# Will this change to a Trainium2 kernel pass its check?

The kernel runs 3 model parts in a row (ditxl, bertb, codegen350) on the 8 cores of one Trainium2 chip. It is written with Tile and Bass and kept as a source tree under src/, which a build step joins into one file. The check builds it, runs it in the instruction-level simulator with the race detector on, and compares the outputs with a reference. The source before the change passes.

## The change

~~~diff
--- a/src/ditxl/gates.py
+++ b/src/ditxl/gates.py
@@ -1,25 +1,19 @@
-from concourse import mybir
 from src.ditxl.config import CHUNK, MY_T
-ALU = mybir.AluOpType
 GATES = ((18, "dgate2"), (45, "dgate5"))
-def pool(c):
-    g, a, s = c.pool, c.a, c.s
-    g.wait_ge(s.m_dve, 6)
-    for f in range(6):
-        for i in range(3):
-            k = GATES[f // 3][0] + 3 * (f % 3) + i
-            t = g.tensor_scalar(a["dg_rep"][:, 3 * f + i, :], a["ones_b"][:, 0:MY_T], a["dmod"][:, k : k + 1], None, op0=ALU.mult)
-        t.then_inc(s.g_pool, 1)
+def dve(c):
+    c.dve.drain()
+    c.dve.tensor_copy(c.a["dmod_b"][:], c.a["dmod"][:]).then_inc(c.s.m_dve, 1)
 def pe(c, banks):
-    c.pe.wait_ge(c.s.const, 3)
+    c.pe.wait_ge(c.s.m_dve, 7)
     c.pe.wait_ge(c.s.v_dve, 4)
     for f in range(6):
-        c.pe.wait_ge(c.s.g_pool, f + 1)
         if f >= len(banks):
             c.pe.wait_ge(c.s.g_act, f + 1 - len(banks))
         ps = c.a.bank(banks[f % len(banks)])
         for i in range(3):
-            last = c.pe.matmul(ps[0:MY_T, 128 * i : 128 * i + 128], c.a["dg_rep"][:, 3 * f + i, :], c.a["id_b"][:], start=True, stop=True)
+            k = GATES[f // 3][0] + 3 * (f % 3) + i
+            column = c.a["dmod_b"][:, k : k + 1].to_broadcast([128, MY_T])
+            last = c.pe.matmul(ps[0:MY_T, 128 * i : 128 * i + 128], column, c.a["id_b"][:], start=True, stop=True)
         last.then_inc(c.s.g_pe, 1)
 def act(c, banks):
     for f in range(6):
--- a/src/ditxl/layer.py
+++ b/src/ditxl/layer.py
@@ -28,9 +28,7 @@
     mod.second_send(c)
     qkv.value_pool(c)
     attn.mix_send(c, 0)
-    gates.pool(c)
     attn.mix_send(c, 1)
-    proj.pool_residual(c)
     mlp.pad(c)
     proj.pool_rstd(c)
     proj.send(c)
@@ -43,7 +41,7 @@
     ln1.columns_pe(c)
     steps(c, ATTN_PE, {"Q": qkv.pair_pe, "V": qkv.value_pe, "S": attn.scores_pe, "T": attn.turn_pe, "M": mod.second_pe, "X": attn.mix_pe})
     warm(c, 8, c.a["dw_qkv"][:, 0, :, :].rearrange("p w e -> p (w e)"))
-    gates.pe(c, (6, 7))
+    gates.pe(c, (6, 7, 0))
     proj.pe(c)
     mlp.up_pe(c)
     steps(c, MLP, {"D": mlp.down_pe, "U": mlp.sum_pe})
@@ -53,7 +51,7 @@
         ln1.tile_act(c, n)
     ln1.columns_out(c, (2, 5, 8), True)
     steps(c, ATTN_ACT, {"Q": qkv.pair_out, "V": qkv.value_out, "E": attn.exp_act})
-    gates.act(c, (6, 7))
+    gates.act(c, (6, 7, 0))
     proj.act(c)
     preload(c, AF.Gelu_apprx_tanh)
     mlp.up_act(c)
@@ -72,6 +70,7 @@
     table = {"Q": qkv.pair_out, "S": attn.max_dve, "T": attn.turn_dve, "M": mod.second_dve, "X": attn.mix_dve}
     table["N"] = lambda c: mod.total(c, 18, 54, "dmod_all2", c.s.rx_mod2)
     steps(c, ATTN_DVE, table)
+    gates.dve(c)
     proj.dve(c)
     steps(c, MLP, {"D": lambda c, i: mlp.down_out(c, i, 0), "U": mlp.sum_dve})
 
--- a/src/ditxl/loads.py
+++ b/src/ditxl/loads.py
@@ -44,7 +44,7 @@
     pid = c.sp.partition_id()
     load("own1", a["dx_own"][0:48, :], x["ditxl_x"][bass.ds(pid * 48 + HALF, 48), :])
     load("own0", a["dx_own"][48:96, :], x["ditxl_x"][bass.ds(pid * 48, 48), :])
-    load("bo", a["dbo"][:], x["ditxl_b_o"][:].partition_broadcast(MY_T))
+    load("bo", a["dbo"][:], x["ditxl_b_o"][:].partition_broadcast(1))
     load("bd", a["dbd"][:], x["ditxl_b_down"][:].partition_broadcast(MY_T))
     issue_parts(c, AT, "w_up", 3, a["dw_up"][:], x["ditxl_w_up"][:, :].rearrange("(k p) c -> p k c", p=128))
     wd = x["ditxl_w_down"]
--- a/src/ditxl/plan.py
+++ b/src/ditxl/plan.py
@@ -10,15 +10,15 @@
         [("dqk", (72, 2, 2, T), BF), ("dv", (128, 6, 2, E + 1), BF), ("dpT", (128, 2, 6, T), BF), ("dp", (128, 4, T), BF)],
         [("dh2_all", (128, 8, KT * MY_T), BF), ("dhidT", (128, 5, T), BF), ("dsend", (128, 6, D), BF)],
     ],
-    "kt": [[("dg_rep", (128, 18, MY_T), BF), ("dgap", (128, 576), BF),
+    "kt": [[("dgap", (128, 2304), BF),
             ("dgate2", (MY_T, D), F32), ("dgate5", (MY_T, D), F32), ("dx1", (MY_T, D), F32)]],
     "act": [[
         ("dy", (MY_T, D), BF),
         ("dcond", (128, 2), BF), ("dtanh", (128, 2), F32), ("dsilu", (128, 2), BF),
-        ("dmod_part", (128, 54), F32), ("dmod_all", (128, 8, 18), F32), ("dmod_all2", (128, 8, 36), F32), ("dmod", (128, 54), F32),
+        ("dmod_part", (128, 54), F32), ("dmod_all", (128, 8, 18), F32), ("dmod_all2", (128, 8, 36), F32), ("dmod", (128, 54), F32), ("dmod_b", (128, 54), BF),
         ("dst", (128, 6, 18), F32), ("dmv", (128, 6, 2), F32), ("drstd", (128, 6), F32), ("dnb", (128, 6), F32), ("dbq", (72, 2), F32),
         ("dnmax", (128, 12), F32), ("drinv", (MY_T, 16), F32), ("dbv", (128, MY_E), BF),
-        ("dx_own", (MY_T, D), BF), ("dbo", (MY_T, D), BF), ("dbd", (MY_T, D), BF),
+        ("dx_own", (MY_T, D), BF), ("dbo", (1, D), BF), ("dbd", (MY_T, D), BF),
         ("dxn2", (MY_T, D), BF), ("dmix", (MY_T, 8, MY_E), BF), ("dmix_all", (MY_T, 8, MY_E), BF),
         ("dmixT", (128, KT * MY_T), BF), ("dh2T", (128, KT * MY_T), BF),
         ("dtmp", (MY_T, CHUNK), F32),
--- a/src/ditxl/proj.py
+++ b/src/ditxl/proj.py
@@ -21,14 +21,15 @@
     for i, ks in enumerate(HALVES):
         transposes(c.nc, turned(c, 4 + i, ks), [mix[:, 128 * k : 128 * k + 128] for k in ks], a["id_b"]).then_inc(s.p_pe, 1)
     c.pe.wait_ge(s.s_exp, 12)
-    for n in names("wo", 3):
+    for n in (*names("wo", 3), "bo"):
         c.pe.wait_ge(*landed(c, AT[n]))
     for n in range(3):
         for k in range(KT):
             if n == 0 and k in (0, 5):
                 c.pe.wait_ge(s.p_act if k else s.p_dve, 1)
-            last = c.pe.matmul(a.bank(1 + n)[0:MY_T, 0:CHUNK], a["dmixT"][:, tile(k)], a["dw_o"][:, k, at(n)], start=k == 0, stop=k == KT - 1)
-        last.then_inc(s.p_pe, 1)
+            c.pe.matmul(a.bank(1 + n)[0:MY_T, 0:CHUNK], a["dmixT"][:, tile(k)], a["dw_o"][:, k, at(n)], start=k == 0, stop=False)
+        bias = a["dbo"][:, at(n)]
+        c.pe.matmul(a.bank(1 + n)[0:MY_T, 0:CHUNK], a["ones_b"][0:1, 0:MY_T], bias, start=False, stop=True).then_inc(s.p_pe, 1)
     c.pe.wait_ge(s.g_act, 6)
     for n in range(3):
         c.pe.wait_ge(s.p_dve, 3 + n)
@@ -49,13 +50,6 @@
         else:
             last = c.dve.tensor_scalar(a["dh2T"][:, tile(k)], piece_bank(c, n)[:, tile(i)], gain, bias, op0=ALU.mult, op1=ALU.add)
     last.then_inc(c.s.p_act if n == 1 else c.s.p_dve, 1)
-def pool_residual(c):
-    c.pool.wait_ge(c.s.g_act, 3)
-    for n in ("bo", "own1", "own0"):
-        c.pool.wait_ge(*landed(c, AT[n]))
-    c.pool.tensor_tensor(c.a["dx1"][:], c.a["dgate2"][:], c.a["dbo"][:], ALU.mult)
-    c.pool.drain()
-    c.pool.tensor_tensor(c.a["dx1"][:], c.a["dx1"][:], c.a["dx_own"][:], ALU.add).then_inc(c.s.p_pool, 1)
 def pool_rstd(c):
     c.pool.wait_ge(c.s.p_dve, 2)
     norms.rstd(c, c.a["drstd"][0:MY_T, 0:1], c.a["dmv"][0:MY_T, 0, 1:2], EPS).then_inc(c.s.p_pool, 1)
@@ -63,18 +57,20 @@
     a, s, v = c.a, c.s, c.dve
     v.wait_ge(s.p_pe, 1)
     v.tensor_copy(a["dmixT"][:, 0 : 5 * MY_T], turned(c, 4, HALVES[0])).then_inc(s.p_dve, 1)
-    v.wait_ge(s.p_pool, 1)
+    v.wait_ge(s.g_act, 3)
+    for n in ("own1", "own0"):
+        v.wait_ge(*landed(c, AT[n]))
     st, mv = a["dst"][0:MY_T, 0, :], a["dmv"][0:MY_T, 0, :]
     for n in range(3):
         v.wait_ge(s.p_pe, 3 + n)
         v.tensor_tensor(a["dtmp"][:], a.bank(1 + n)[0:MY_T, 0:CHUNK], a["dgate2"][:, at(n)], ALU.mult)
         v.drain()
-        v.tensor_tensor(a["dx1"][:, at(n)], a["dtmp"][:], a["dx1"][:, at(n)], ALU.add)
+        v.tensor_tensor(a["dx1"][:, at(n)], a["dtmp"][:], a["dx_own"][:, at(n)], ALU.add)
         v.drain()
         v.bn_stats(st[:, 6 * n : 6 * n + 6], a["dx1"][:, at(n)])
     v.drain()
     v.bn_aggr(mv, st).then_inc(s.p_dve, 1)
-    v.wait_ge(s.p_pool, 2)
+    v.wait_ge(s.p_pool, 1)
     for n in range(3):
         norms.shift_scale(c.nc, a["dxn2"][:, at(n)], a["dx1"][:, at(n)], mv[:, 0:1], a["drstd"][0:MY_T, 0:1]).then_inc(s.p_dve, 1)
     piece_out(c, 0)
~~~

## Review

The diff moves the gate broadcast from a pool copy to a matmul whose first operand is a broadcast column, and gives gates.pe and gates.act a third bank, 0. The hunk of gates.py stops at the head of act. How do the unchanged act lines pick their bank, and which counts do they wait for?

~~~text
$ cat -n src/ditxl/gates.py | sed -n '1,40p'
1	from concourse import mybir
2	from src.ditxl.config import CHUNK, MY_T
3	ALU = mybir.AluOpType
4	GATES = ((18, "dgate2"), (45, "dgate5"))
5	def pool(c):
6	    g, a, s = c.pool, c.a, c.s
7	    g.wait_ge(s.m_dve, 6)
8	    for f in range(6):
9	        for i in range(3):
10	            k = GATES[f // 3][0] + 3 * (f % 3) + i
11	            t = g.tensor_scalar(a["dg_rep"][:, 3 * f + i, :], a["ones_b"][:, 0:MY_T], a["dmod"][:, k : k + 1], None, op0=ALU.mult)
12	        t.then_inc(s.g_pool, 1)
13	def pe(c, banks):
14	    c.pe.wait_ge(c.s.const, 3)
15	    c.pe.wait_ge(c.s.v_dve, 4)
16	    for f in range(6):
17	        c.pe.wait_ge(c.s.g_pool, f + 1)
18	        if f >= len(banks):
19	            c.pe.wait_ge(c.s.g_act, f + 1 - len(banks))
20	        ps = c.a.bank(banks[f % len(banks)])
21	        for i in range(3):
22	            last = c.pe.matmul(ps[0:MY_T, 128 * i : 128 * i + 128], c.a["dg_rep"][:, 3 * f + i, :], c.a["id_b"][:], start=True, stop=True)
23	        last.then_inc(c.s.g_pe, 1)
24	def act(c, banks):
25	    for f in range(6):
26	        c.act.wait_ge(c.s.g_pe, f + 1)
27	        out = c.a[GATES[f // 3][1]][:, CHUNK * (f % 3) : CHUNK * (f % 3) + CHUNK]
28	        c.act.copy(out, c.a.bank(banks[f % len(banks)])[0:MY_T, 0:CHUNK]).then_inc(c.s.g_act, 1)
~~~

In gates.py lines 24 to 28 act waits for g_pe of f + 1 and picks banks[f % len(banks)], the same rule as pe, so both sides follow the tuple. Hazards so far: bank 0 may have another user, the tile dgap in the kt group of plan.py is resized, and the m_dve count of 7 may be met early. From the plan.py hunk: what lies in each group, and where do dg_rep and dgap sit?

~~~text
$ cat -n src/ditxl/plan.py | sed -n '1,80p'
1	from src.common.arena import BF, F32
2	from src.ditxl.config import CHUNK, D, E, HID, KT, MY_E, MY_T, T
3	PLAN = {
4	    "r1": [[("dw_mod", (128, 6 * D), BF), ("dw_mod16", (16, 6 * D), BF)]],
5	    "r2": [[("dx", (128, 6, D), BF), ("dhT", (128, KT, T), BF)]],
6	    "r3": [[("dw_qkv", (128, KT, 3, MY_E), BF)]],
7	    "r4": [[("dw_o", (128, KT, D), BF)], [("drecv", (MY_T, 8, D), BF)]],
8	    "r5": [[("dw_up", (128, KT, HID), BF), ("dw_down", (128, 5, D), BF)]],
9	    "r6": [
10	        [("dqk", (72, 2, 2, T), BF), ("dv", (128, 6, 2, E + 1), BF), ("dpT", (128, 2, 6, T), BF), ("dp", (128, 4, T), BF)],
11	        [("dh2_all", (128, 8, KT * MY_T), BF), ("dhidT", (128, 5, T), BF), ("dsend", (128, 6, D), BF)],
12	    ],
13	    "kt": [[("dg_rep", (128, 18, MY_T), BF), ("dgap", (128, 576), BF),
14	            ("dgate2", (MY_T, D), F32), ("dgate5", (MY_T, D), F32), ("dx1", (MY_T, D), F32)]],
15	    "act": [[
16	        ("dy", (MY_T, D), BF),
17	        ("dcond", (128, 2), BF), ("dtanh", (128, 2), F32), ("dsilu", (128, 2), BF),
18	        ("dmod_part", (128, 54), F32), ("dmod_all", (128, 8, 18), F32), ("dmod_all2", (128, 8, 36), F32), ("dmod", (128, 54), F32),
19	        ("dst", (128, 6, 18), F32), ("dmv", (128, 6, 2), F32), ("drstd", (128, 6), F32), ("dnb", (128, 6), F32), ("dbq", (72, 2), F32),
20	        ("dnmax", (128, 12), F32), ("drinv", (MY_T, 16), F32), ("dbv", (128, MY_E), BF),
21	        ("dx_own", (MY_T, D), BF), ("dbo", (MY_T, D), BF), ("dbd", (MY_T, D), BF),
22	        ("dxn2", (MY_T, D), BF), ("dmix", (MY_T, 8, MY_E), BF), ("dmix_all", (MY_T, 8, MY_E), BF),
23	        ("dmixT", (128, KT * MY_T), BF), ("dh2T", (128, KT * MY_T), BF),
24	        ("dtmp", (MY_T, CHUNK), F32),
25	    ]],
26	}
~~~

The diff adds an increment of m_dve in gates.dve and a wait for 7 in gates.pe, and removes two increments, of g_pool and p_pool. Which lines in src increment or wait on m_dve, g_pool, p_pool, g_act, v_dve, const, and which lines take a bank?

~~~text
$ grep -rnE 'm_dve|g_pool|p_pool|g_act|v_dve|s\.const|\.bank\(|s_exp' src
src/ditxl/gates.py:7:    g.wait_ge(s.m_dve, 6)
src/ditxl/gates.py:12:        t.then_inc(s.g_pool, 1)
src/ditxl/gates.py:14:    c.pe.wait_ge(c.s.const, 3)
src/ditxl/gates.py:15:    c.pe.wait_ge(c.s.v_dve, 4)
src/ditxl/gates.py:17:        c.pe.wait_ge(c.s.g_pool, f + 1)
src/ditxl/gates.py:19:            c.pe.wait_ge(c.s.g_act, f + 1 - len(banks))
src/ditxl/gates.py:20:        ps = c.a.bank(banks[f % len(banks)])
src/ditxl/gates.py:28:        c.act.copy(out, c.a.bank(banks[f % len(banks)])[0:MY_T, 0:CHUNK]).then_inc(c.s.g_act, 1)
src/ditxl/proj.py:23:    c.pe.wait_ge(s.s_exp, 12)
src/ditxl/proj.py:30:            last = c.pe.matmul(a.bank(1 + n)[0:MY_T, 0:CHUNK], a["dmixT"][:, tile(k)], a["dw_o"][:, k, at(n)], start=k == 0, stop=k == KT - 1)
src/ditxl/proj.py:32:    c.pe.wait_ge(s.g_act, 6)
src/ditxl/proj.py:53:    c.pool.wait_ge(c.s.g_act, 3)
src/ditxl/proj.py:58:    c.pool.tensor_tensor(c.a["dx1"][:], c.a["dx1"][:], c.a["dx_own"][:], ALU.add).then_inc(c.s.p_pool, 1)
src/ditxl/proj.py:61:    norms.rstd(c, c.a["drstd"][0:MY_T, 0:1], c.a["dmv"][0:MY_T, 0, 1:2], EPS).then_inc(c.s.p_pool, 1)
src/ditxl/proj.py:66:    v.wait_ge(s.p_pool, 1)
src/ditxl/proj.py:70:        v.tensor_tensor(a["dtmp"][:], a.bank(1 + n)[0:MY_T, 0:CHUNK], a["dgate2"][:, at(n)], ALU.mult)
src/ditxl/proj.py:77:    v.wait_ge(s.p_pool, 2)
src/ditxl/layer.py:76:    steps(c, MLP, {"D": lambda c, i: mlp.down_out(c, i, 0), "U": mlp.sum_dve})
src/ditxl/mlp.py:19:        return c.pe.matmul(c.a.bank(n % 8)[0 : HT[m], 0:CHUNK], w, h2[:, 4 * half : 4 * half + 4, k, :], start=k == 0, stop=k == KT - 1)
src/ditxl/mlp.py:41:        ps = c.a.bank(n % 8)[0 : HT[m], 0:CHUNK].rearrange("p (r c t) -> p r c t", r=4, c=6)
src/ditxl/mlp.py:56:            last = c.pe.matmul(c.a.bank(DOWN[q % 6])[:, 0:CHUNK], hid, c.a["dw_down"][:, m, at(ORDER[i])], start=m == 0, stop=m == 4)
src/ditxl/mlp.py:61:        out, ps = c.a["dsend"][:, q % 6, at(ORDER[i])], c.a.bank(DOWN[q % 6])[:, 0:CHUNK]
src/ditxl/mlp.py:77:    c.pool.wait_ge(c.s.g_act, 6)
src/ditxl/mlp.py:86:        last = c.pe.matmul(c.a.bank(SUM[i])[0:MY_T, 0:CHUNK], c.a["id_b"][0:MY_T, 0:MY_T], c.a["drecv"][:, r, at(ORDER[i])], start=r == 0, stop=r == 7)
src/ditxl/mlp.py:88:def sum_dve(c, i):
src/ditxl/mlp.py:93:    c.dve.tensor_tensor(c.a["dtmp"][:], c.a.bank(SUM[i])[0:MY_T, 0:CHUNK], c.a["dgate5"][:, cols], ALU.mult)
src/ditxl/attn.py:7:    return c.a.bank(2 * (n % 2), 2).rearrange("p (c s) -> p c s", c=2)[:, :, 0:CHUNK]
src/ditxl/attn.py:14:        c.pe.wait_ge(c.s.s_exp, n - 1)
src/ditxl/attn.py:27:    softmax.exp(c.nc, out, two_banks(c, n), c.a["dnmax"][:, n : n + 1]).then_inc(c.s.s_exp, 1)
src/ditxl/attn.py:29:    c.pe.wait_ge(c.s.s_exp, n + 1)
src/ditxl/attn.py:40:    return c.a.bank(6 + half)[0:MY_T, 0 : 4 * (E + 1)].rearrange("p (j e) -> p j e", j=4)
src/ditxl/attn.py:46:            c.pe.wait_ge(c.s.v_dve, half + 1)
src/ditxl/attn.py:51:                out = c.a.bank(6 + half)[0:m, (E + 1) * j : (E + 1) * (j + 1)]
src/ditxl/attn.py:61:        c.dve.tensor_tensor(out, ps[:, :, 0:E], r.unsqueeze(2).to_broadcast([MY_T, 4, E]), ALU.mult).then_inc(c.s.v_dve, 1)
src/ditxl/attn.py:63:    c.pool.wait_ge(c.s.v_dve, 2 * h + 2)
src/ditxl/mod.py:23:    last.then_inc(c.s.m_dve, 1)
src/ditxl/mod.py:25:    ps, a = c.a.bank(bank), c.a
src/ditxl/mod.py:32:    c.pe.wait_ge(c.s.m_dve, 1)
src/ditxl/mod.py:39:    c.pe.wait_ge(c.s.const, 2)
src/ditxl/mod.py:43:    c.dve.tensor_copy(c.a["dmod_part"][:, 0:18], c.a.bank(0)[:, 0:18]).then_inc(c.s.m_dve, 1)
(99 lines in all)
~~~

plan.py line 13 has kt in one group, dg_rep of 18 by MY_T bf16 then dgap of 576, then dgate2, dgate5, dx1. The grep shows attn.py line 7 giving banks from 2 * (n % 2), two at a time, so bank 0 is a scores bank, and mod.py line 43 reads bank 0; its list was cut short. What orders the last readers of bank 0 and banks 6 and 7 in attn.py?

~~~text
$ cat -n src/ditxl/attn.py | sed -n '1,80p'
1	from concourse import mybir
2	from src.common import exchange, softmax
3	from src.common.blocks import transposes
4	from src.ditxl.config import CHUNK, E, MY_T
5	ALU = mybir.AluOpType
6	def two_banks(c, n):
7	    return c.a.bank(2 * (n % 2), 2).rearrange("p (c s) -> p c s", c=2)[:, :, 0:CHUNK]
8	def scores_pe(c, n):
9	    h, t = divmod(n, 6)
10	    if t == 0:
11	        c.pe.wait_ge(c.s.q_act, 2 + 2 * h)
12	        c.pe.wait_ge(c.s.q_dve, 2 + 2 * h)
13	    if n >= 2:
14	        c.pe.wait_ge(c.s.s_exp, n - 1)
15	    for i in (0, 1):
16	        q, k = c.a["dqk"][:, 0, h, 128 * t : 128 * t + 128], c.a["dqk"][:, 1, h, CHUNK * i : CHUNK * i + CHUNK]
17	        last = c.pe.matmul(two_banks(c, n)[:, i, :], q, k, start=True, stop=True)
18	    last.then_inc(c.s.s_pe, 1)
19	def max_dve(c, n):
20	    c.dve.wait_ge(c.s.s_pe, n + 1)
21	    softmax.minus_max(c.nc, c.a["dnmax"][:, n : n + 1], two_banks(c, n)).then_inc(c.s.s_max, 1)
22	def exp_act(c, n):
23	    c.act.wait_ge(c.s.s_max, n + 1)
24	    if n >= 4:
25	        c.act.wait_ge(c.s.t_pe, n - 3)
26	    out = c.a["dp"][:, n % 4, :].rearrange("p (c s) -> p c s", c=2)
27	    softmax.exp(c.nc, out, two_banks(c, n), c.a["dnmax"][:, n : n + 1]).then_inc(c.s.s_exp, 1)
28	def turn_pe(c, n):
29	    c.pe.wait_ge(c.s.s_exp, n + 1)
30	    if n >= 2:
31	        c.pe.wait_ge(c.s.t_ev, n - 1)
32	    p = c.a["dp"][:, n % 4, :]
33	    transposes(c.nc, c.a.bank16(4 + n % 2)[:, 0:768], [p[:, 128 * s : 128 * s + 128] for s in range(6)], c.a["id_b"]).then_inc(c.s.t_pe, 1)
34	def turn_dve(c, n):
35	    h, t = divmod(n, 6)
36	    c.dve.wait_ge(c.s.t_pe, n + 1)
37	    src = c.a.bank16(4 + n % 2)[:, 0:768].rearrange("p (s t) -> p s t", s=6)
38	    c.dve.tensor_copy(c.a["dpT"][:, h, :, 128 * t : 128 * t + 128], src).then_inc(c.s.t_ev, 1)
39	def mix_bank(c, half):
40	    return c.a.bank(6 + half)[0:MY_T, 0 : 4 * (E + 1)].rearrange("p (j e) -> p j e", j=4)
41	def mix_pe(c, h):
42	    c.pe.wait_ge(c.s.t_ev, 6 * h + 6)
43	    c.pe.wait_ge(c.s.q_pool, 7)
44	    for half in (0, 1):
45	        if h == 1:
46	            c.pe.wait_ge(c.s.v_dve, half + 1)
47	        for j in range(4):
48	            at = MY_T * (4 * half + j)
49	            m = min(128, 768 - at)
50	            for s in range(6):
51	                out = c.a.bank(6 + half)[0:m, (E + 1) * j : (E + 1) * (j + 1)]
52	                last = c.pe.matmul(out, c.a["dpT"][:, h, s, at : at + m], c.a["dv"][:, s, h, :], start=s == 0, stop=s == 5)
53	        last.then_inc(c.s.v_pe, 1)
54	def mix_dve(c, h):
55	    for half in (0, 1):
56	        c.dve.wait_ge(c.s.v_pe, 2 * h + half + 1)
57	        ps, r = mix_bank(c, half), c.a["drinv"][:, 8 * h + 4 * half : 8 * h + 4 * half + 4]
58	        c.dve.reciprocal(r, ps[:, :, E])
59	        c.dve.drain()
60	        out = c.a["dmix"][:, 4 * half : 4 * half + 4, E * h : E * h + E]
61	        c.dve.tensor_tensor(out, ps[:, :, 0:E], r.unsqueeze(2).to_broadcast([MY_T, 4, E]), ALU.mult).then_inc(c.s.v_dve, 1)
62	def mix_send(c, h):
63	    c.pool.wait_ge(c.s.v_dve, 2 * h + 2)
64	    at = slice(E * h, E * h + E)
65	    exchange.all_to_all(c, c.a["dmix_all"][:, :, at], c.a["dmix"][:, :, at], c.s.rx_mix)
~~~

The grep also placed the m_dve increments in mod.py at lines 23 and 43 at least. Which lines there increment m_dve, how often, and which bank does the second modulation part use?

~~~text
$ cat -n src/ditxl/mod.py | sed -n '1,80p'
1	from concourse import mybir
2	from src.common import exchange
3	from src.common.blocks import transposes
4	from src.common.stream import landed
5	from src.bertb.config import COL_Q as BERT_Q, SCALE as BERT_SCALE
6	from src.ditxl.config import COL_MOD, COL_Q, SCALE
7	from src.ditxl.loads import AT, ROWS
8	ALU, AF, X = mybir.AluOpType, mybir.ActivationFunctionType, mybir.AxisListType
9	PARTS = ((slice(0, 128), slice(0, 1)), (slice(0, 16), slice(1, 2)))
10	def silu_act(c):
11	    c.act.wait_ge(*landed(c, AT["cond"]))
12	    c.act.wait_ge(*landed(c, AT["cond16"]))
13	    for p, i in PARTS:
14	        c.act.activation(c.a["dtanh"][p, i], c.a["dcond"][p, i], AF.Tanh, scale=0.5).then_inc(c.s.m_act, 1)
15	def silu_dve(c):
16	    c.dve.wait_ge(c.s.m_act, 2)
17	    for p, i in PARTS:
18	        t = c.a["dtanh"][p, i]
19	        c.dve.tensor_scalar(t, t, 1.0, 0.5, op0=ALU.add, op1=ALU.mult)
20	    c.dve.drain()
21	    for p, i in PARTS:
22	        last = c.dve.tensor_tensor(c.a["dsilu"][p, i], c.a["dtanh"][p, i], c.a["dcond"][p, i], ALU.mult)
23	    last.then_inc(c.s.m_dve, 1)
24	def part(c, lo, hi, bank):
25	    ps, a = c.a.bank(bank), c.a
26	    for w, (p, i) in zip(("dw_mod", "dw_mod16"), PARTS):
27	        for m in range(lo, hi):
28	            first, end = i.start == 0 and m == lo, i.start == 1
29	            last = c.pe.matmul(ps[:, m : m + 1], a[w][:, 128 * m : 128 * m + 128], a["dsilu"][p, i], start=first, stop=end, skip_group_check=True)
30	    last.then_inc(c.s.m_pe, 1)
31	def first_pe(c):
32	    c.pe.wait_ge(c.s.m_dve, 1)
33	    c.pe.wait_ge(*landed(c, AT["mod"]))
34	    c.pe.wait_ge(*landed(c, AT["mod16"]))
35	    part(c, 0, 18, 0)
36	def pack_pe(c):
37	    for n in ROWS:
38	        c.pe.wait_ge(*landed(c, AT[n]))
39	    c.pe.wait_ge(c.s.const, 2)
40	    transposes(c.nc, c.a.bank16(1)[:, 0:152], [c.a["rows"][:], c.a["rows2"][:]], c.a["id_b"]).then_inc(c.s.m_pe, 1)
41	def first_dve(c):
42	    c.dve.wait_ge(c.s.m_pe, 1)
43	    c.dve.tensor_copy(c.a["dmod_part"][:, 0:18], c.a.bank(0)[:, 0:18]).then_inc(c.s.m_dve, 1)
44	def first_send(c):
45	    c.pool.wait_ge(c.s.m_dve, 2)
46	    exchange.gather(c, c.a["dmod_all"][:], c.a["dmod_part"][:, 0:18], c.s.rx_mod)
47	def pack_dve(c):
48	    cols = c.a["cols"]
49	    c.dve.wait_ge(c.s.m_pe, 2)
50	    c.dve.tensor_copy(cols[:], c.a.bank16(1)[:, 0:128])
51	    c.dve.tensor_copy(c.a["cols2"][:], c.a.bank16(1)[:, 128:152])
52	    c.dve.drain()
53	    c.dve.tensor_scalar(cols[:, BERT_Q : BERT_Q + 6], cols[:, BERT_Q : BERT_Q + 6], BERT_SCALE, None, op0=ALU.mult)
54	    for at in (COL_MOD + 9, COL_MOD + 36):
55	        c.dve.tensor_scalar(cols[:, at : at + 9], cols[:, at : at + 9], 1.0, None, op0=ALU.add)
56	    c.dve.tensor_scalar(c.a["dbq"][:], cols[0:72, COL_Q : COL_Q + 2], SCALE, None, op0=ALU.mult).then_inc(c.s.m_dve, 1)
57	def total(c, lo, hi, name, rx):
58	    a, v = c.a, c.dve
59	    v.wait_ge(rx, exchange.PER_SEND)
60	    v.tensor_reduce(a["dmod"][:, lo:hi], a[name][:].rearrange("p r m -> p m r"), X.X, ALU.add)
61	    v.drain()
62	    v.tensor_tensor(a["dmod"][:, lo:hi], a["dmod"][:, lo:hi], a["cols"][:, COL_MOD + lo : COL_MOD + hi], ALU.add).then_inc(c.s.m_dve, 1)
63	def second_pe(c):
64	    c.pe.wait_ge(*landed(c, AT["mod_b"]))
65	    c.pe.wait_ge(*landed(c, AT["mod16_b"]))
66	    c.pe.wait_ge(c.s.q_dve, 4)
67	    part(c, 18, 54, 7)
68	def second_dve(c):
69	    c.dve.wait_ge(c.s.m_pe, 3)
70	    c.dve.tensor_copy(c.a["dmod_part"][:, 18:54], c.a.bank(7)[:, 18:54]).then_inc(c.s.m_dve, 1)
71	def second_send(c):
72	    c.pool.wait_ge(c.s.m_dve, 5)
73	    exchange.gather(c, c.a["dmod_all2"][:], c.a["dmod_part"][:, 18:54], c.s.rx_mod2)
~~~

The layer.py hunks add gates.dve after the attention steps and remove two pool calls. Which steps precede gates on the tensor, scalar and vector engines, in which order, and what stands ahead of mlp.pad on the pool engine?

~~~text
$ cat -n src/ditxl/layer.py | sed -n '1,80p'
1	from src.common import consts
2	from concourse import mybir
3	from src.common.blocks import preload, warm
4	from src.common.order import steps
5	from src.bertb import loads as bertb
6	from src.ditxl import attn, gates, ln1, loads, mlp, mod, proj, qkv
7	AF = mybir.ActivationFunctionType
8	SENDS = 10
9	MLP = "D0 D1 D2 U0 U1 U2"
10	ATTN_PE = "Q0 Q1 S0 S1 Q2 T0 S2 Q3 T1 S3 T2 S4 M T3 S5 V0 T4 S6 V1 T5 S7 V2 T6 S8 V3 T7 S9 V4 T8 S10 V5 T9 S11 X0 T10 T11 X1"
11	ATTN_ACT = "Q0 E0 Q2 E1 E2 E3 E4 E5 V0 E6 V1 E7 V2 E8 V3 E9 V4 E10 V5 E11"
12	ATTN_DVE = "Q1 S0 S1 T0 S2 Q3 T1 S3 T2 S4 M T3 S5 T4 S6 T5 S7 T6 S8 T7 S9 T8 S10 T9 S11 X0 T10 T11 X1 N"
13	def run(c):
14	    loads.first(c)
15	    bertb.early(c)
16	    pool(c)
17	    pe(c)
18	    act(c)
19	    dve(c)
20	def pool(c):
21	    consts.make(c)
22	    qkv.ones(c)
23	    for n in range(2):
24	        ln1.tile_pool(c, n)
25	    mod.first_send(c)
26	    for n in range(2, 6):
27	        ln1.tile_pool(c, n)
28	    mod.second_send(c)
29	    qkv.value_pool(c)
30	    attn.mix_send(c, 0)
31	    gates.pool(c)
32	    attn.mix_send(c, 1)
33	    proj.pool_residual(c)
34	    mlp.pad(c)
35	    proj.pool_rstd(c)
36	    proj.send(c)
37	    mlp.residual(c)
38	    mlp.down_send(c)
39	    c.pool.wait_ge(c.s.tx, SENDS * c.pool.remote_dma_broadcast_local_sem_inc)
40	def pe(c):
41	    mod.first_pe(c)
42	    mod.pack_pe(c)
43	    ln1.columns_pe(c)
44	    steps(c, ATTN_PE, {"Q": qkv.pair_pe, "V": qkv.value_pe, "S": attn.scores_pe, "T": attn.turn_pe, "M": mod.second_pe, "X": attn.mix_pe})
45	    warm(c, 8, c.a["dw_qkv"][:, 0, :, :].rearrange("p w e -> p (w e)"))
46	    gates.pe(c, (6, 7))
47	    proj.pe(c)
48	    mlp.up_pe(c)
49	    steps(c, MLP, {"D": mlp.down_pe, "U": mlp.sum_pe})
50	def act(c):
51	    mod.silu_act(c)
52	    for n in range(6):
53	        ln1.tile_act(c, n)
54	    ln1.columns_out(c, (2, 5, 8), True)
55	    steps(c, ATTN_ACT, {"Q": qkv.pair_out, "V": qkv.value_out, "E": attn.exp_act})
56	    gates.act(c, (6, 7))
57	    proj.act(c)
58	    preload(c, AF.Gelu_apprx_tanh)
59	    mlp.up_act(c)
60	    for i in range(3):
61	        mlp.down_out(c, i, 1)
62	def dve(c):
63	    mod.silu_dve(c)
64	    for n in range(2):
65	        ln1.tile_dve(c, n)
66	    mod.first_dve(c)
67	    mod.pack_dve(c)
68	    for n in range(2, 6):
69	        ln1.tile_dve(c, n)
70	    mod.total(c, 0, 18, "dmod_all", c.s.rx_mod)
71	    ln1.columns_out(c, (0, 1, 3, 4, 6, 7), False)
72	    table = {"Q": qkv.pair_out, "S": attn.max_dve, "T": attn.turn_dve, "M": mod.second_dve, "X": attn.mix_dve}
73	    table["N"] = lambda c: mod.total(c, 18, 54, "dmod_all2", c.s.rx_mod2)
74	    steps(c, ATTN_DVE, table)
75	    proj.dve(c)
76	    steps(c, MLP, {"D": lambda c, i: mlp.down_out(c, i, 0), "U": mlp.sum_dve})
~~~

m_dve gets seven increments, mod.py 23, 43, 56, 62 twice, 70, plus the new one, all issued by the vector engine, so 7 means dmod_b is written. In layer.py, mlp.pad follows mix_send 1 without the old waits. gates.pe drops const 3, while proj.pe now reads ones_b. Who writes ones_b, const, dbo, dx1, and which lines name the kt and act regions?

~~~text
$ grep -rnE '"?ones_b|const\b|dbo|dx_own|"dx1"|"kt"|"act"|dgap|def warm|dgate5|p_pool|const,' src
src/ditxl/gates.py:4:GATES = ((18, "dgate2"), (45, "dgate5"))
src/ditxl/gates.py:11:            t = g.tensor_scalar(a["dg_rep"][:, 3 * f + i, :], a["ones_b"][:, 0:MY_T], a["dmod"][:, k : k + 1], None, op0=ALU.mult)
src/ditxl/gates.py:14:    c.pe.wait_ge(c.s.const, 3)
src/ditxl/proj.py:56:    c.pool.tensor_tensor(c.a["dx1"][:], c.a["dgate2"][:], c.a["dbo"][:], ALU.mult)
src/ditxl/proj.py:58:    c.pool.tensor_tensor(c.a["dx1"][:], c.a["dx1"][:], c.a["dx_own"][:], ALU.add).then_inc(c.s.p_pool, 1)
src/ditxl/proj.py:61:    norms.rstd(c, c.a["drstd"][0:MY_T, 0:1], c.a["dmv"][0:MY_T, 0, 1:2], EPS).then_inc(c.s.p_pool, 1)
src/ditxl/proj.py:66:    v.wait_ge(s.p_pool, 1)
src/ditxl/proj.py:72:        v.tensor_tensor(a["dx1"][:, at(n)], a["dtmp"][:], a["dx1"][:, at(n)], ALU.add)
src/ditxl/proj.py:74:        v.bn_stats(st[:, 6 * n : 6 * n + 6], a["dx1"][:, at(n)])
src/ditxl/proj.py:77:    v.wait_ge(s.p_pool, 2)
src/ditxl/proj.py:79:        norms.shift_scale(c.nc, a["dxn2"][:, at(n)], a["dx1"][:, at(n)], mv[:, 0:1], a["drstd"][0:MY_T, 0:1]).then_inc(s.p_dve, 1)
src/ditxl/mlp.py:78:    c.pool.tensor_tensor(c.a["dgate2"][:], c.a["dgate5"][:], c.a["dbd"][:], ALU.mult)
src/ditxl/mlp.py:80:    c.pool.tensor_tensor(c.a["dx1"][:], c.a["dx1"][:], c.a["dgate2"][:], ALU.add).then_inc(c.s.f_pool, 1)
src/ditxl/mlp.py:93:    c.dve.tensor_tensor(c.a["dtmp"][:], c.a.bank(SUM[i])[0:MY_T, 0:CHUNK], c.a["dgate5"][:, cols], ALU.mult)
src/ditxl/mlp.py:95:    c.dve.tensor_tensor(c.a["dy"][:, cols], c.a["dtmp"][:], c.a["dx1"][:, cols], ALU.add).then_inc(c.s.f_dve, 1)
src/ditxl/plan.py:13:    "kt": [[("dg_rep", (128, 18, MY_T), BF), ("dgap", (128, 576), BF),
src/ditxl/plan.py:14:            ("dgate2", (MY_T, D), F32), ("dgate5", (MY_T, D), F32), ("dx1", (MY_T, D), F32)]],
src/ditxl/plan.py:15:    "act": [[
src/ditxl/plan.py:21:        ("dx_own", (MY_T, D), BF), ("dbo", (MY_T, D), BF), ("dbd", (MY_T, D), BF),
src/ditxl/mod.py:39:    c.pe.wait_ge(c.s.const, 2)
src/ditxl/loads.py:24:    c.sp.wait_ge(c.s.const, 1)
src/ditxl/loads.py:45:    load("own1", a["dx_own"][0:48, :], x["ditxl_x"][bass.ds(pid * 48 + HALF, 48), :])
src/ditxl/loads.py:46:    load("own0", a["dx_own"][48:96, :], x["ditxl_x"][bass.ds(pid * 48, 48), :])
src/ditxl/loads.py:47:    load("bo", a["dbo"][:], x["ditxl_b_o"][:].partition_broadcast(MY_T))
src/ditxl/ln1.py:26:    c.pe.wait_ge(c.s.const, 2)
src/common/arena.py:6:SIZES = {"const": 8192, "r1": 36864, "r2": 27648, "r3": 9216, "r4": 20736, "r5": 21888, "r6": 36864, "act": 30720, "kt": 20480}
src/common/order.py:12:        for n, engine in (("pe", c.pe), ("act", c.act), ("dve", c.dve), ("pool", c.pool)):
src/common/order.py:16:        for n in ("pe", "act", "dve", "pool"):
src/common/consts.py:5:    "const": [[
src/common/consts.py:6:        ("id_b", (128, 128), BF), ("id_f", (128, 128), F32), ("perm", (128, 96), BF), ("ones_b", (128, 128), BF),
src/common/consts.py:17:    g.memset(a["rows"][:], 0.0).then_inc(c.s.const, 1)
src/common/consts.py:21:    where(g, a["id_b"][:], [[-1, 128]], 0, 1).then_inc(c.s.const, 1)
src/common/consts.py:22:    for t in ("perm", "ones_b", "id_f", "ones_f", "shift", "hsel"):
src/common/consts.py:31:    g.tensor_tensor(a["mask24"][:], a["id_f"][0:48, 0:24], a["id_f"][0:48, 24:48], ALU.add).then_inc(c.s.const, 1)
src/common/blocks.py:19:def warm(c, n, rhs, bank=0):
src/bertb/plan.py:10:    "kt": [[
src/bertb/plan.py:14:    "act": [[
src/codegen350/plan.py:10:    "act": [[
~~~

The grep earlier placed a g_act wait of 6 at mlp.py line 77 and the banks n % 8 at line 19. What does mlp.pad write, and what do up_pe and residual wait for?

~~~text
$ cat -n src/ditxl/mlp.py | sed -n '1,80p'
1	from concourse import mybir
2	from src.common import exchange
3	from src.common.arena import BF
4	from src.common.blocks import warm
5	from src.common.stream import landed, names
6	from src.ditxl.config import CHUNK, COL_UP, D, HT, KT, MY_T, T
7	from src.ditxl.loads import AT
8	ALU, AF = mybir.AluOpType, mybir.ActivationFunctionType
9	DOWN = (4, 5, 6, 7, 0, 1)
10	SUM = (2, 3, 2)
11	ORDER = (2, 0, 1)
12	def at(n):
13	    return slice(CHUNK * n, CHUNK * n + CHUNK)
14	def up_pe(c):
15	    h2 = c.a["dh2_all"][:].rearrange("p r (k t) -> p r k t", k=KT)
16	    def product(n, k):
17	        m, half = divmod(n, 2)
18	        w = c.a["dw_up"][:, k, 128 * m : 128 * m + HT[m]]
19	        return c.pe.matmul(c.a.bank(n % 8)[0 : HT[m], 0:CHUNK], w, h2[:, 4 * half : 4 * half + 4, k, :], start=k == 0, stop=k == KT - 1)
20	    for n in names("w_up", 3):
21	        c.pe.wait_ge(*landed(c, AT[n]))
22	    c.pe.wait_ge(c.s.p_dve, 7)
23	    c.pe.wait_ge(c.s.p_act, 2)
24	    warm(c, 20, c.a["dw_up"][:, 0, 0:512])
25	    for piece, rx in enumerate((c.s.rx_h2a, c.s.rx_h2b, c.s.rx_h2c)):
26	        c.pe.wait_ge(rx, exchange.PER_SEND)
27	        if piece < 2:
28	            for k in range(3 * piece, 3 * piece + 3):
29	                for n in range(8):
30	                    product(n, k)
31	    for n in range(10):
32	        if n >= 8:
33	            c.pe.wait_ge(c.s.u_act, n - 7)
34	        for k in range(6 if n < 8 else 0, KT):
35	            last = product(n, k)
36	        last.then_inc(c.s.u_pe, 1)
37	def up_act(c):
38	    for n in range(10):
39	        m, half = divmod(n, 2)
40	        c.act.wait_ge(c.s.u_pe, n + 1)
41	        ps = c.a.bank(n % 8)[0 : HT[m], 0:CHUNK].rearrange("p (r c t) -> p r c t", r=4, c=6)
42	        out = c.a["dhidT"][0 : HT[m], m, :].rearrange("p (c r t) -> p r c t", c=6, r=8)[:, 4 * half : 4 * half + 4]
43	        bias = c.a["cols"][0 : HT[m], COL_UP + m : COL_UP + m + 1]
44	        c.act.activation(out, ps, AF.Gelu_apprx_tanh, bias=bias).then_inc(c.s.u_act, 1)
45	def down_pe(c, i):
46	    if i == 0:
47	        for n in (*names("w_down", 2), "w_down64"):
48	            c.pe.wait_ge(*landed(c, AT[n]))
49	        c.pe.wait_ge(c.s.u_act, 10)
50	        c.pe.wait_ge(c.s.d_pool, 2)
51	    for q in range(6 * i, 6 * i + 6):
52	        if q >= 6:
53	            c.pe.wait_ge(c.s.d_act if q % 2 else c.s.d_dve, q // 2 - 2)
54	        for m in range(5):
55	            hid = c.a["dhidT"][:, m, 128 * (q % 6) : 128 * (q % 6) + 128]
56	            last = c.pe.matmul(c.a.bank(DOWN[q % 6])[:, 0:CHUNK], hid, c.a["dw_down"][:, m, at(ORDER[i])], start=m == 0, stop=m == 4)
57	        last.then_inc(c.s.d_pe, 1)
58	def down_out(c, i, odd):
59	    for q in range(6 * i + odd, 6 * i + 6, 2):
60	        (c.act if odd else c.dve).wait_ge(c.s.d_pe, q + 1)
61	        out, ps = c.a["dsend"][:, q % 6, at(ORDER[i])], c.a.bank(DOWN[q % 6])[:, 0:CHUNK]
62	        (c.act.copy if odd else c.dve.tensor_copy)(out, ps).then_inc(c.s.d_act if odd else c.s.d_dve, 1)
63	def down_send(c):
64	    for i, rx in enumerate((c.s.rx_rs0, c.s.rx_rs1, c.s.rx_rs2)):
65	        c.pool.wait_ge(c.s.d_dve, 3 * i + 3)
66	        c.pool.wait_ge(c.s.d_act, 3 * i + 3)
67	        exchange.send(c, c.a["drecv"][:, :, at(ORDER[i])], c.a["dsend"][:, :, at(ORDER[i])], rx, rearrange="R (S p) t f -> S (p t) R f")
68	def pad(c):
69	    c.pool.drain()
70	    c.pool.memset(c.a["dw_down"][64:128, 4, :], 0.0).then_inc(c.s.d_pool, 1)
71	    c.pool.wait_ge(c.s.v_pe, 4)
72	    c.pool.memset(c.a["dhidT"][64:128, 4, :], 0.0).then_inc(c.s.d_pool, 1)
73	    c.pool.drain()
74	def residual(c):
75	    c.pool.wait_ge(*landed(c, AT["bd"]))
76	    c.pool.wait_ge(c.s.p_dve, 5)
77	    c.pool.wait_ge(c.s.g_act, 6)
78	    c.pool.tensor_tensor(c.a["dgate2"][:], c.a["dgate5"][:], c.a["dbd"][:], ALU.mult)
79	    c.pool.drain()
80	    c.pool.tensor_tensor(c.a["dx1"][:], c.a["dx1"][:], c.a["dgate2"][:], ALU.add).then_inc(c.s.f_pool, 1)
~~~

mlp.pad writes dw_down rows before its own v_pe 4 wait and dhidT rows after it, residual waits for p_dve 5 and g_act 6, and blocks.py 19 warms bank 0 from the tensor engine. Tenants under r5 remain to be seen. The added dmod_b shifts later act tiles. Does bertb/plan.py rely on gaps in act and kt?

~~~text
$ cat -n src/bertb/plan.py | sed -n '1,60p'
1	from src.common.arena import BF, F32
2	from src.bertb.config import D, E, HEADS, HM, KT, MY_T
3	VECTORS = ("bbv", "bbo", "bga", "bba", "bbd", "bgm", "bbm")
4	PLAN = {
5	    "r1": [[("bw_up", (128, KT, HM * 128), BF)]],
6	    "r2": [[("bw_qkv", (128, 3, KT, D), BF)]],
7	    "r3": [[("bw_o", (128, KT, D), BF)]],
8	    "r4": [[("bxT3_all", (128, 8, KT * MY_T), BF)]],
9	    "r6": [[("bw_down", (128, HM, D), BF)]],
10	    "kt": [[
11	        ("bkT_all", (128, 8, KT * MY_T), BF), ("bv_all", (128, 3, HEADS, E + 1), BF),
12	        ("bp", (128, 6, 384), BF), ("bpT", (128, 6, 384), BF), ("bmix", (MY_T, D), BF),
13	    ]],
14	    "act": [[
15	        ("dy_stays", (128, 1152), BF),
16	        ("bxT", (128, KT * MY_T), BF), ("bqT", (128, KT, 64), BF), ("bkT", (128, KT * MY_T), BF), ("bv", (MY_T, HEADS, E + 1), BF),
17	        ("bnmax", (128, 6), F32), ("brinv", (MY_T, HEADS), F32), ("bmixT", (128, KT * MY_T), BF),
18	        ("bx1", (MY_T, D), F32), ("bt", (MY_T, D), F32), ("bxn", (MY_T, D), BF), ("bx1T", (128, KT * MY_T), BF), ("bhidT", (128, HM * MY_T), BF),
19	        ("bst", (MY_T, 24), F32), ("bmv", (MY_T, 2), F32), ("brstd", (MY_T, 1), F32),
20	        *((n, (MY_T, D), BF) for n in VECTORS),
21	        ("by", (MY_T, D), BF), ("bxT3", (128, KT * MY_T), BF),
22	    ]],
23	}
~~~

ones_b is listed in consts.py line 22 and const is raised at 17, 21 and 31, so const 3 may be what ordered ones_b for the tensor engine. Are the writes of ones_b drained or followed by an increment which the tensor engine still waits for?

~~~text
$ cat -n src/common/consts.py | sed -n '1,45p'
1	from concourse import mybir
2	from src.common.arena import BF, F32
3	ALU = mybir.AluOpType
4	PLAN = {
5	    "const": [[
6	        ("id_b", (128, 128), BF), ("id_f", (128, 128), F32), ("perm", (128, 96), BF), ("ones_b", (128, 128), BF),
7	        ("rows", (128, 128), BF),
8	        ("cols", (128, 128), F32),
9	        ("mask24", (48, 24), F32), ("hsel", (48, 128), F32), ("ones_f", (128, 1), F32), ("mhalf", (128, 2), F32), ("junk", (128, 2), F32),
10	        ("shift", (48, 96), BF), ("rows2", (24, 128), BF), ("cols2", (128, 24), F32),
11	    ]],
12	}
13	def where(g, t, pattern, base, step, op=ALU.is_equal):
14	    return g.affine_select(t, t, pattern=pattern, compare_op=op, fill=0.0, base=base, channel_multiplier=step)
15	def make(c):
16	    g, a = c.pool, c.a
17	    g.memset(a["rows"][:], 0.0).then_inc(c.s.const, 1)
18	    g.memset(a["mhalf"][:], -0.5)
19	    g.memset(a["id_b"][:], 1.0)
20	    g.drain()
21	    where(g, a["id_b"][:], [[-1, 128]], 0, 1).then_inc(c.s.const, 1)
22	    for t in ("perm", "ones_b", "id_f", "ones_f", "shift", "hsel"):
23	        g.memset(a[t][:], 1.0)
24	    g.drain()
25	    where(g, a["id_f"][:], [[-1, 128]], 0, 1)
26	    where(g, a["perm"][:].rearrange("p (c n) -> p c n", c=6), [[-1, 6], [-6, 16]], 0, 1)
27	    where(g, a["shift"][:], [[-1, 96]], 48, 1)
28	    where(g, a["hsel"][:, 0:64], [[0, 64]], 23, -1, ALU.is_ge)
29	    where(g, a["hsel"][:, 64:128], [[0, 64]], -24, 1, ALU.is_ge)
30	    g.drain()
31	    g.tensor_tensor(a["mask24"][:], a["id_f"][0:48, 0:24], a["id_f"][0:48, 24:48], ALU.add).then_inc(c.s.const, 1)
~~~

ones_b is filled at consts.py 22 to 23 and drained at 24, so a later pool increment that the tensor engine awaits, such as q_pool 7, would order it. bertb's act list reserves only dy_stays, so its vectors lie over ditxl tiles. Which lines raise q_pool, which waits guard bertb's loads, and does a file outside ditxl touch g_pool?

~~~text
$ grep -rnE 'q_pool|g_pool|sp\.wait_ge|act\.wait_ge\(c?\.?s\.(f|g|m|p)_|act\.wait_ge\(\*|[^_]s\.(f_dve|f_pool)|load\("b[a-z]+"|def early|SIZES|align|-\(-|// 32|// 64|sbuf' src
src/ditxl/gates.py:12:        t.then_inc(s.g_pool, 1)
src/ditxl/gates.py:17:        c.pe.wait_ge(c.s.g_pool, f + 1)
src/ditxl/gates.py:26:        c.act.wait_ge(c.s.g_pe, f + 1)
src/ditxl/proj.py:84:    c.act.wait_ge(s.p_pe, 2)
src/ditxl/mlp.py:80:    c.pool.tensor_tensor(c.a["dx1"][:], c.a["dx1"][:], c.a["dgate2"][:], ALU.add).then_inc(c.s.f_pool, 1)
src/ditxl/mlp.py:83:        c.pe.wait_ge(c.s.f_dve, 1)
src/ditxl/mlp.py:90:        c.dve.wait_ge(c.s.f_pool, 1)
src/ditxl/mlp.py:95:    c.dve.tensor_tensor(c.a["dy"][:, cols], c.a["dtmp"][:], c.a["dx1"][:, cols], ALU.add).then_inc(c.s.f_dve, 1)
src/ditxl/mlp.py:100:    c.pool.wait_ge(c.s.f_dve, 3)
src/ditxl/attn.py:43:    c.pe.wait_ge(c.s.q_pool, 7)
src/ditxl/mod.py:11:    c.act.wait_ge(*landed(c, AT["cond"]))
src/ditxl/mod.py:12:    c.act.wait_ge(*landed(c, AT["cond16"]))
src/ditxl/loads.py:24:    c.sp.wait_ge(c.s.const, 1)
src/ditxl/loads.py:35:    load("bup", a["rows2"][:], x["bertb_b_up"].rearrange("(n p) -> n p", p=128))
src/ditxl/loads.py:42:    load("bv", a["dbv"][:], x["ditxl_b_v"][:].partition_broadcast(128))
src/ditxl/loads.py:47:    load("bo", a["dbo"][:], x["ditxl_b_o"][:].partition_broadcast(MY_T))
src/ditxl/loads.py:48:    load("bd", a["dbd"][:], x["ditxl_b_down"][:].partition_broadcast(MY_T))
src/ditxl/qkv.py:8:    c.pool.memset(c.a["dv"][:, :, :, E : E + 1], 1.0).then_inc(c.s.q_pool, 1)
src/ditxl/qkv.py:28:        c.act.wait_ge(c.s.m_dve, 3)
src/ditxl/qkv.py:56:        c.pool.tensor_tensor(v, v, c.a["dbv"][:].rearrange("p (h e) -> p h e", h=2), ALU.add).then_inc(c.s.q_pool, 1)
src/common/arena.py:6:SIZES = {"const": 8192, "r1": 36864, "r2": 27648, "r3": 9216, "r4": 20736, "r5": 21888, "r6": 36864, "act": 30720, "kt": 20480}
src/common/arena.py:8:for _name, _bytes in SIZES.items():
src/common/arena.py:25:                        at += -(-n // 32) * 32
src/common/arena.py:27:        slab = nc.alloc_sbuf_tensor("arena", [128, sum(SIZES.values()) // 2], BF)
src/common/arena.py:28:        assert nc.sbuf_base <= FIRST + sum(SIZES.values()) + 32, (nc.sbuf_base, slab)
src/common/arena.py:33:            self.made[name] = self.nc.alloc_sbuf_tensor_at(name, list(shape), dtype, offset=offset)
src/common/stream.py:6:        c.sp.wait_ge(c.ring[i % r], 16 * (i // r))
src/bertb/loads.py:11:def early(c):
src/bertb/loads.py:13:    c.sp.wait_ge(c.s.m_pe, 3)
src/bertb/loads.py:15:    c.sp.wait_ge(c.s.q_pe, 10)
src/bertb/loads.py:16:    c.sp.wait_ge(c.s.rx_h2c, PER_SEND)
src/bertb/loads.py:27:    c.sp.wait_ge(c.s.rx_k, PER_SEND)
src/bertb/qkv.py:19:        pe.wait_ge(s.f_dve, 2 + half)
src/bertb/qkv.py:74:    c.sp.wait_ge(c.s.rx_v, exchange.PER_SHARED)
src/codegen350/loads.py:15:    c.sp.wait_ge(s.bp_pe, 3)
src/codegen350/loads.py:23:    c.sp.wait_ge(c.s.bd_pe, 1)
src/codegen350/loads.py:24:    c.sp.wait_ge(c.s.rx_x3, PER_SEND)
src/codegen350/loads.py:30:    c.sp.wait_ge(c.s.rx_y1, PER_SHARED)
~~~

q_pool is raised by pool at qkv.py 8 and 56, after the consts drain, and attn.py 43 waits for 7, so ones_b is ordered. g_pool has no reader outside gates.py. arena.py 25 rounds to 32 bytes, so dmod_b of 108 bytes moves later act tiles by 128. What do the bertb loads write early, and behind which waits?

~~~text
$ cat -n src/bertb/loads.py | sed -n '1,60p'
1	from src.common.exchange import PER_SEND
2	from src.common.stream import issue, issue_parts, names
3	from src.bertb.config import MY_T
4	from src.bertb.plan import VECTORS
5	from src.ditxl.loads import LOADS as BEFORE
6	PARTS = {"up": 6, "q": 2, "k": 2, "v": 2, "o": 2, "next_up": 2, "next_down": 2, "down": 6}
7	NAMES = [n for w in ("up", "q", "k", "v", "o", *VECTORS, "next_up", "next_down", "down") for n in (names(w, PARTS[w]) if w in PARTS else [w])]
8	AT = {n: BEFORE + i for i, n in enumerate(NAMES)}
9	LOADS = BEFORE + len(NAMES)
10	KEYS = dict(zip(VECTORS, ("b_v", "b_o", "g_a", "b_a", "b_down", "g_m", "b_m")))
11	def early(c):
12	    w = {n: c.x[f"bertb_w_{n}"][:, :].rearrange("(k p) c -> p k c", p=128) for n in ("q", "k", "v", "o", "up")}
13	    c.sp.wait_ge(c.s.m_pe, 3)
14	    issue_parts(c, AT, "up", PARTS["up"], c.a["bw_up"][:], w["up"])
15	    c.sp.wait_ge(c.s.q_pe, 10)
16	    c.sp.wait_ge(c.s.rx_h2c, PER_SEND)
17	    for i, n in enumerate("qkv"):
18	        issue_parts(c, AT, n, PARTS[n], c.a["bw_qkv"][:, i, :, :], w[n])
19	    issue_parts(c, AT, "o", PARTS["o"], c.a["bw_o"][:], w["o"])
20	def vectors(c):
21	    for n in VECTORS:
22	        issue(c, AT[n], c.a[n][:], c.x[f"bertb_{KEYS[n]}"][:].partition_broadcast(MY_T))
23	def following(c):
24	    for n in ("up", "down"):
25	        issue_parts(c, AT, f"next_{n}", PARTS[f"next_{n}"], c.a[f"cw_{n}"][:], c.x[f"codegen350_w_{n}"][:, :].rearrange("(k p) c -> p k c", p=128))
26	def late(c):
27	    c.sp.wait_ge(c.s.rx_k, PER_SEND)
28	    issue_parts(c, AT, "down", PARTS["down"], c.a["bw_down"][:], c.x["bertb_w_down"][:, :].rearrange("(k p) c -> p k c", p=128))
29	def parts(weight):
30	    return [AT[n] for n in names(weight, PARTS[weight])]
~~~

bertb/loads.py waits at 13, 15, 16 before bw_qkv, but those lines do not show who calls vectors (20 to 22). The act shift of 128 bytes against bertb's vectors therefore stays open. The other hazards were followed through counts, banks and program order. Does the changed kernel pass the check?

## Verdict

1. The change feeds gate columns from dmod_b by stride-0 broadcast, adds bank 0, adds the bias in PSUM and removes pool work.
2. dmod_b: mod.py 23, 43, 56, 62 twice and 70 raise m_dve six times on the vector engine; gates.dve drains and makes it seven, so the wait for 7 orders dmod_b.
3. ones_b: const 3 is dropped, but consts.py 23 to 24 fill and drain it before pool raises q_pool (qkv.py 8, 56), and attn.py 43 waits for 7.
4. Bank 0: T10 on the tensor engine waits s_exp 11, after exp 10, the last scores reader of bank 0; warm is on the same engine. proj.py 32 waits g_act 6 before the later users.
5. p_pool: the residual's increment is gone, so pool_rstd meets the wait for 1. dx1 is then written by the vector engine; pool reads it behind p_dve 5 (mlp.py 76).
6. mlp.pad runs earlier, but dhidT waits v_pe 4, after the last reads of dpT.
7. kt: 18 * 96 + 576 = 2304 elements, so dgate2 keeps its offset.
8. act: dmod_b moves later tiles by 128 bytes; bertb's vectors lie over some of them. The call of vectors was not read, so this is open, likely harmless, and the weightiest risk. Acceptance of the broadcast operand is also unread, likely fine. The kernel likely passes.

Forecast: passes.

## The check

~~~text
tile_stack_ditxl_bertb_codegen350.py: 37 modules, 1638 lines
Relative error of output 0 in the simulator: 2.482e-03
Relative error of output 1 in the simulator: 4.499e-03
Relative error of output 2 in the simulator: 6.048e-03
1 passed
~~~

## What the pass rests on

The changed kernel passed, with relative errors of 2.482e-03, 4.499e-03 and 6.048e-03. Which message shows that the wait for m_dve 7 in gates.pe guards dmod_b? The sixth increment, mod.total at mod.py 62, precedes the copy in gates.dve. Does the check fail when gates.pe waits for only that sixth increment?

The wait for m_dve 7 in gates.pe orders the vector engine's copy into dmod_b before the tensor engine's matmuls read its broadcast columns. With 6, mod.total at mod.py line 62 already meets the wait, while gates.dve still has to drain and copy. The v_dve 4 wait also precedes the copy on the vector engine. The matmul's read of dmod_b is then unordered with the copy's write.

~~~diff
--- a/src/ditxl/gates.py
+++ b/src/ditxl/gates.py
@@ -4,7 +4,7 @@
     c.dve.drain()
     c.dve.tensor_copy(c.a["dmod_b"][:], c.a["dmod"][:]).then_inc(c.s.m_dve, 1)
 def pe(c, banks):
-    c.pe.wait_ge(c.s.m_dve, 7)
+    c.pe.wait_ge(c.s.m_dve, 6)
     c.pe.wait_ge(c.s.v_dve, 4)
     for f in range(6):
         if f >= len(banks):
~~~

The check should fail in the simulator on dmod_b, either as a data race between the vector copy and the gate matmul on the tensor engine, or as an uninitialized read of dmod_b.

~~~text
tile_stack_ditxl_bertb_codegen350.py: 37 modules, 1638 lines
E   concourse.bass_interp.WorkerRaceCondition: Worker process crashed during simulation: 2 (exit code 1)
E   Worker 2 raised bass_rust.RaceCondition: Single-core race (core 1)
E   READ(timed_kernel/dmod_b_919) without proper synchronization with prior op WRITE(timed_kernel/dmod_b_919) which is DVE instruction #89, but this READ is only synchronized with DVE instructions through #88.
E   Prior Instruction I-1555 : DVE TensorCopy out=[dt.bfloat16@timed_kernel/dmod_b_919_set:[[54, 128], [1, 54]]] in=[dt.float32@timed_kernel/dmod_1278_set:[[54, 128], [1, 54]]]  update:S[k_m_dve]++1 layer=timed_kernel
E   Current Instruction I-920 :  PE Matmult wait:S[k_v_dve]>=4 out=[dt.float32@psum_set+3072:[[4096, 96], [1, 128]]] in=[dt.bfloat16@timed_kernel/id_b_210_set:[[128, 128], [1, 128]], dt.bfloat16@timed_kernel/dmod_b_919_set+18:[[54, 128], [0, 96]]] start_tensor_calc=True stop_tensor_calc=True tile_size=(128, 128) tile_position=(0, 0)  layer=timed_kernel
E   Prior WRITE AP: PhysicalAccessPattern(ap=[[54, 128], [1, 54]], offset=0, dtype=dt.bfloat16, dynamic_ap_info=None, memref='timed_kernel/dmod_b_919', memsetref='timed_kernel/dmod_b_919_set', shape_register=None, bass_ap=None)
E   Current READ AP: PhysicalAccessPattern(ap=[[54, 128], [0, 96]], offset=18, dtype=dt.bfloat16, dynamic_ap_info=None, memref='timed_kernel/dmod_b_919', memsetref='timed_kernel/dmod_b_919_set', shape_register=None, bass_ap=None)
E   Shadow view of prior WRITE:855
E   Shadow view of current READ:856
E   Prior Instruction Traceback:
E     File "test_sim_stack_ditxl_bertb_codegen350.py", line 1161, in test_tile_stack_ditxl_bertb_codegen350
E       _rtest()
E     File "test_sim_stack_ditxl_bertb_codegen350.py", line 867, in test_tile_stack_ditxl_bertb_codegen350
E       _ret = tile_stack_ditxl_bertb_codegen350_kernel(tc, ins, outs)
E     File "src/main.py:7, in tile_stack_ditxl_bertb_codegen350_kernel
E       schedule__program(tc, ins, outs)
E     File "src/schedule.py:16, in schedule__program
E       ditxl_layer__run(c)
E     File "src/ditxl/layer.py:19, in ditxl_layer__run
E       ditxl_layer__dve(c)
E     File "src/ditxl/layer.py:73, in ditxl_layer__dve
E       ditxl_gates__dve(c)
E     File "src/ditxl/gates.py:5, in ditxl_gates__dve
E       c.dve.tensor_copy(c.a["dmod_b"][:], c.a["dmod"][:]).then_inc(c.s.m_dve, 1)
E   Current Instruction Traceback:
E     File "test_sim_stack_ditxl_bertb_codegen350.py", line 1161, in test_tile_stack_ditxl_bertb_codegen350
E       _rtest()
E     File "test_sim_stack_ditxl_bertb_codegen350.py", line 867, in test_tile_stack_ditxl_bertb_codegen350
E       _ret = tile_stack_ditxl_bertb_codegen350_kernel(tc, ins, outs)
E     File "src/main.py:7, in tile_stack_ditxl_bertb_codegen350_kernel
E       schedule__program(tc, ins, outs)
E     File "src/schedule.py:16, in schedule__program
E       ditxl_layer__run(c)
E     File "src/ditxl/layer.py:17, in ditxl_layer__run
E       ditxl_layer__pe(c)
E     File "src/ditxl/layer.py:44, in ditxl_layer__pe
E       ditxl_gates__pe(c, (6, 7, 0))
E     File "src/ditxl/gates.py:16, in ditxl_gates__pe
E       last = c.pe.matmul(ps[0:ditxl_config__MY_T, 128 * i : 128 * i + 128], column, c.a["id_b"][:], start=True, stop=True)
E   caused by RuntimeError: in instruction I-920: OpDebugInfo(OpDebugInfoData { op_name: None, tensorizer_id: None, filename: Some("tile_stack_ditxl_bertb_codegen350.py"), lineno: Some(1249), bass_funcname: Some("ditxl_gates__pe"), kernel_name: Some("test_tile_stack_ditxl_bertb_codegen350:timed_kernel"), 
1 failed
~~~

## Why

In src/ditxl/gates.py, gates.dve drains, copies dmod into dmod_b and raises m_dve with that copy. The six earlier increments stand in mod.py at lines 23, 43, 56, 62 (run twice) and 70, so the wait for 7 in gates.pe is met only by the copy. With 6, the race detector reported a RaceCondition: the matmul's read of dmod_b was synchronized with the vector engine only through instruction 88, while the copy was 89. The runs do not isolate the other parts, such as bank 0, the dropped wait for const 3, or the act tiles that dmod_b moves. In both passing versions gates.pe waited for a count raised with or after the write of its gate operand; in the failing one the count was complete before that write.

Read before the verdict: src/ditxl/gates.py:1-40, src/ditxl/plan.py:1-80, src/ditxl/attn.py:1-80, src/ditxl/mod.py:1-80, src/ditxl/layer.py:1-80, src/ditxl/mlp.py:1-80, src/bertb/plan.py:1-60, src/common/consts.py:1-45, src/bertb/loads.py:1-60.
